# Will this change to a Trainium2 kernel pass its check?

The kernel runs 3 model parts in a row (lintf, moonenc, read2) on the 8 cores of one Trainium2 chip. It is written with Tile and Bass and kept as a source tree under src/, which a build step joins into one file. The check builds it, runs it in the instruction-level simulator with the race detector on, and compares the outputs with a reference. The source before the change passes.

## The change

~~~diff
--- a/src/common/arena.py
+++ b/src/common/arena.py
@@ -3,11 +3,11 @@
 SIZE = {BF: 2, F32: 4}
 REGIONS = {
     "const": (0, 6400),
-    "mail": (6400, 3136),
-    "moon": (9536, 66560),
-    "table": (76096, 55296),
-    "flip": (131392, 55296),
-    "live": (186688, 26144),
+    "mail": (6400, 3392),
+    "moon": (9792, 66560),
+    "table": (76352, 55296),
+    "flip": (131648, 55296),
+    "live": (186944, 25888),
 }
 TOTAL = 212832
 BANKS, PAIRED = 8, 4
--- a/src/lintf/attend.py
+++ b/src/lintf/attend.py
@@ -1,4 +1,4 @@
-from src.common import norms
+from src.common import norms, warm
 from src.common.core import whole
 from src.lintf import fold, mix, norm1, qkv, scores
 def run(k, t):
@@ -13,6 +13,7 @@
 def tensor(k, t):
     for i in range(3):
         norm1.flip(k, t, i)
+        warm.inline(k, 5, 2)
     fold.sums(k, t)
     norm1.flip(k, t, 3)
     qkv.tokens_ready(k, 0)
@@ -38,8 +39,8 @@
 def scalar(k, t):
     for i in range(6):
         norm1.evacuate(k, t, i)
-        if i in (1, 2):
-            for n in (0, 1) if i == 1 else (2, 3):
+        if i in (0, 1):
+            for n in (0, 1) if i == 0 else (2, 3):
                 fold.weights(k, t, n)
     qkv.scalar(k, t)
     for n in range(6, 12):
@@ -49,7 +50,7 @@
 def vector(k, t):
     for i in range(7):
         norm1.stats(k, t, i)
-        if i == 5:
+        if i == 3:
             for n in range(4, 8):
                 fold.weights(k, t, n)
             fold.biases(k, t)
@@ -65,11 +66,11 @@
     done[(k.scaled, 6)] += [t.h]
     done[(k.flip, 8)] = [t.h, c.ident, t.mix, b[0], b[1], b[2], b[3]]
     done[(k.flip_a, 8)] = [t.hT, b[0], b[1], b[2], b[3], t.mixT]
-    done[(k.e1, 2)] = [t.w_qkv, c.early, c.bias, c.early_f, c.b_v, t.row, t.rows, b[6], b[7]]
+    done[(k.e1, 2)] = [t.w_qkv, c.early, c.bias, c.early_f, c.b_v, t.b_v2, b[6], b[7]]
     done[(k.e2, 4)] = [t.w_qkv, t.w_g, c.early_f]
     done[(k.e3, 4)] = [t.w_qkv, t.w_g, c.early_f]
     done[(k.mm, 4)] = [t.hT, t.w_g, b[0], b[1], b[4], b[5]]
-    done[(k.val, 2)] = [t.hT, t.w_g, c.ones, t.rows, b[2], b[6]]
+    done[(k.val, 2)] = [t.hT, t.w_g, c.ones, t.b_v2, b[2], b[6]]
     done[(k.low, 4)] = [c.bias]
     done[(k.exp, 4)] = [t.elu]
     done[(k.top, 4)] = [t.elu, t.qT, t.kT, c.bias, b[0], b[1], b[4], b[5]]
--- a/src/lintf/fold.py
+++ b/src/lintf/fold.py
@@ -17,10 +17,24 @@
     nc, c = k.nc, k.const
     nc.vector.wait_ge(k.e1, 1)
     nc.vector.tensor_tensor(c.bias[:, 0:2], k.banks[7][:, 0:2], c.early_f[:, 16:18], op=Alu.add)
-    nc.vector.tensor_tensor(t.row[:, 0, :], k.banks[6][:1, :128], c.b_v[:], op=Alu.add)
+    nc.vector.tensor_tensor(t.b_v2[:], k.banks[6][:1, :128], c.b_v[:], op=Alu.add)
     nc.vector.drain()
-    nc.vector.tensor_scalar_add(c.bias[:, 2:4], c.bias[:, 0:2], 1.0)
-    nc.vector.tensor_copy(t.rows[:, 0, :], t.row[:, 0, :])
-    nc.vector.drain()
-    nc.vector.tensor_tensor(t.rows[:, 1, :], t.row[:, 0, :], t.rows[:, 0, :], op=Alu.subtract).then_inc(k.e1, 1)
+    nc.vector.tensor_scalar_add(c.bias[:, 2:4], c.bias[:, 0:2], 1.0).then_inc(k.e1, 1)
+def up(k, t):
+    nc, c = k.nc, k.const
+    gain = constants.column(k, "lintf_g_m")
+    for m in range(4):
+        for n in range(KT):
+            put = nc.tensor.matmul(k.banks[5][:, m:m + 1], t.w_up[:, n, 128 * m:128 * m + 128], c.late[:, 8 + n:9 + n], start=n == 0, stop=n == KT - 1)
+    put.then_inc(k.e1, 1)
+    nc.vector.wait_ge(k.e1, 1)
+    nc.vector.tensor_tensor(t.b_up[:], k.banks[5][:, 0:4], constants.column(k, "lintf_b_mup"), op=Alu.add).then_inc(k.e2, 1)
+    nc.gpsimd.wait_ge(k.e1, 1)
+    for n in range(KT):
+        nc.gpsimd.tensor_scalar(t.w_up[:, n, :], t.w_up[:, n, :], gain[:, n:n + 1], None, op0=Alu.mult).then_inc(k.e0, 1)
+def up_uses(k, t, done):
+    c = k.const
+    done[(k.e0, KT)] = [t.w_up, c.late_f]
+    done[(k.e1, 1)] = [t.w_up, c.late, k.banks[5]]
+    done[(k.e2, 1)] = [t.b_up, c.cols, k.banks[5]]
 
--- a/src/lintf/layer.py
+++ b/src/lintf/layer.py
@@ -1,12 +1,18 @@
 from src.common import exchange
-from src.common.core import BF
-from src.lintf import attend, mlp, outproj
+from src.common.core import BF, whole
+from src.lintf import attend, fold, mlp, outproj
 from src.lintf import finish as last
 def attend_and_share(k, t):
     with exchange.open_(k, 1, t.mixA) as cc:
         attend.run(k, t)
         gain = exchange.scatter(cc, 0, t.mixA[:], t.mixT[:].rearrange("p s i a -> p s (i a)"), "R p S t -> S p R t")
         exchange.arrived(cc, 0, gain, t.mixA)
+def fold_up(k, t):
+    done = {}
+    with k.tc.tile_critical(name="lintf_fold", done=done):
+        fold.up(k, t)
+        fold.up_uses(k, t, done)
+        whole(done)
 def project_and_share(k, t):
     with exchange.open_(k, 5, *t.h2A) as cc:
         outproj.run(k, t)
--- a/src/lintf/mlp.py
+++ b/src/lintf/mlp.py
@@ -1,4 +1,3 @@
-from src.common import constants
 from src.common.core import Act, whole
 from src.lintf.config import TILES
 ORDER = (2, 0, 3, 1)
@@ -17,8 +16,7 @@
     k.nc.scalar.wait_ge(k.mm, n + 1)
     src = k.banks[n][:, :384].rearrange("p (r i a) -> p r i a", r=4, i=TILES)
     dst = t.hidT[:, m, :, 64 * c:64 * c + 64].rearrange("p i (r a) -> p r i a", r=4)
-    bias = constants.column(k, "lintf_b_mup")
-    k.nc.scalar.activation(dst, src, Act.Gelu_apprx_tanh, bias=bias[:, m:m + 1]).then_inc(k.mm_a, 1)
+    k.nc.scalar.activation(dst, src, Act.Gelu_apprx_tanh, bias=t.b_up[:, m:m + 1]).then_inc(k.mm_a, 1)
 def down(k, t, n):
     i, c = n // 2, n % 2
     if n < 4:
@@ -48,7 +46,7 @@
             down(k, t, n)
             keep(k, t, n)
         done[(k.mm, 8)] = [*t.h2A, t.w_up, *b]
-        done[(k.mm_a, 8)] = [t.hidT, k.const.cols, *b]
+        done[(k.mm_a, 8)] = [t.hidT, t.b_up, *b]
         done[(k.pv, 12)] = [t.hidT, t.w_dn, *b[:4]]
         for i in range(TILES):
             done[(k.pv_a, i + 1)] = [t.yp[i]]
--- a/src/lintf/outproj.py
+++ b/src/lintf/outproj.py
@@ -1,4 +1,4 @@
-from src.common import constants, flips, norms, warm
+from src.common import flips, norms, warm
 from src.common.core import Alu, whole
 from src.lintf.config import EPS, KT, OWN
 FLIP_BANKS = (2, 3)
@@ -32,16 +32,11 @@
     for g in range(2):
         flips.flip(k, FLIP_BANKS[g], [t.h2[:, n::KT] for n in range(4 * g, 4 * g + 4)], OWN).then_inc(k.flip, 1)
 def keep(k, t):
-    nc = k.nc
-    gain, bias = constants.column(k, "lintf_g_m"), constants.column(k, "lintf_b_m")
-    nc.scalar.wait_ge(k.flip, 1)
-    nc.vector.wait_ge(k.flip, 2)
-    for g, engine in enumerate((nc.scalar, nc.vector)):
-        for n in range(4 * g, 4 * g + 4):
-            put = flips.gain_out(engine, t.h2T[n // 2][:, n % 2, :], k.half(FLIP_BANKS[g])[:, (n - 4 * g) * OWN:(n - 4 * g + 1) * OWN],
-                                 gain[:, n:n + 1], bias[:, n:n + 1])
-            if n % 2:
-                put.then_inc((k.flip_a, k.flip_d)[g], 1)
+    for c in range(4):
+        engine, event = ((k.nc.scalar, k.flip_a), (k.nc.vector, k.flip_d))[c // 2]
+        engine.wait_ge(k.flip, 1 + c // 2)
+        src = k.half(FLIP_BANKS[c // 2])[:, 2 * OWN * (c % 2):2 * OWN * (c % 2) + 2 * OWN].rearrange("p (n t) -> p n t", n=2)
+        flips.copy_out(engine, t.h2T[c][:], src).then_inc(event, 1)
 def run(k, t):
     done, c, b = {}, k.const, k.banks
     with k.tc.tile_critical(name="lintf_project", done=done):
@@ -56,7 +51,7 @@
         done[(k.mm_d, 2)] = [t.xr, t.res, b[0], b[1]]
         done[(k.e0, 1)] = [t.res, t.h2, k.norm.root, k.norm.shift]
         done[(k.flip, 2)] = [t.h2, c.ident, b[2], b[3], b[4]]
-        done[(k.flip_a, 1)], done[(k.flip_a, 2)] = [t.h2T[0]], [t.h2T[1], c.late_f, b[2]]
-        done[(k.flip_d, 1)], done[(k.flip_d, 2)] = [t.h2T[2]], [t.h2T[3], c.late_f, b[3]]
+        done[(k.flip_a, 1)], done[(k.flip_a, 2)] = [t.h2T[0]], [t.h2T[1], b[2]]
+        done[(k.flip_d, 1)], done[(k.flip_d, 2)] = [t.h2T[2]], [t.h2T[3], b[3]]
         whole(done)
 
--- a/src/lintf/plan.py
+++ b/src/lintf/plan.py
@@ -8,10 +8,10 @@
         ("h", "table", 30720, (128, 3, 1024), BF),
         ("elu", "table", 36864, (128, 4, 384), F32),
         ("w_g", "table", 43008, (128, 3, 8, 128), BF),
-        ("row", "table", 49152, (1, 1, 128), F32),
-        ("rows", "table", 49664, (1, 2, 128), BF),
+        ("b_v2", "table", 49664, (1, 128), BF),
         ("w_o", "flip", 0, (128, 8, 1024), BF),
         ("w_up", "flip", 16384, (128, 8, 512), BF),
+        ("b_up", "flip", 54272, (128, 4), F32),
         ("w_dn", "flip", 24576, (128, 4, 1024), BF),
         *((f"h2A{c}", "flip", 32768 + 3072 * c, (128, 8, 2, 96), BF) for c in range(4)),
         ("hidT", "flip", 45056, (128, 4, 6, 128), BF),
@@ -23,7 +23,7 @@
         ("va", "live", 12288, (128, 6, 2, 65), BF),
         ("mix", "live", 13856, (128, 6, 128), BF),
         ("mixT", "mail", 0, (128, 8, 6, 16), BF),
-        ("mixA", "live", 19616, (128, 8, 96), BF),
+        ("mixA", "mail", 1856, (128, 8, 96), BF),
         ("res", "live", 13856, (96, 1024), F32),
         *((f"h2T{c}", "mail", 384 * c, (128, 2, 96), BF) for c in range(4)),
         ("xr", "live", 21152, (96, 1024), BF),
@@ -38,9 +38,8 @@
 def first_loads(t, ins):
     x = ins["lintf_x"]
     loads = [(t.x[i], t.x[i][:], x[128 * i:128 * i + 128, :]) for i in range(6)]
-    for j, n in enumerate(("w_q", "w_k", "w_v")):
-        loads.append((t.w_qkv, t.w_qkv[:, j], ins["lintf_" + n].rearrange("(p k) n -> p k n", p=128)))
-    return loads
+    qkv = [(t.w_qkv, t.w_qkv[:, j], ins["lintf_" + n].rearrange("(p k) n -> p k n", p=128)) for j, n in enumerate(("w_q", "w_k", "w_v"))]
+    return loads[:3] + qkv + loads[3:]
 def later_loads(t, ins):
     loads = []
     for w, n, order, parts in ((t.w_o, "w_o", "(k p)", 4), (t.w_up, "w_mup", "(p k)", 2), (t.w_dn, "w_mdown", "(k p)", 2)):
--- a/src/lintf/qkv.py
+++ b/src/lintf/qkv.py
@@ -17,8 +17,7 @@
         out, at = ps[:, i * 128:i * 128 + 128], (3 * c + i) * 128
         for n in range(KT):
             nc.tensor.matmul(out, t.hT[:, n, at:at + 128], t.w_g[:, 2, n, :], start=n == 0, stop=False)
-        for j in range(2):
-            put = nc.tensor.matmul(out, k.const.ones[:1, :], t.rows[:, j, :], start=False, stop=j == 1)
+        put = nc.tensor.matmul(out, k.const.ones[:1, :], t.b_v2[:], start=False, stop=True)
     put.then_inc(k.val, 1)
 def low(k, t, n):
     k.nc.vector.wait_ge(k.mm, n + 1)
--- a/src/moonenc/enter.py
+++ b/src/moonenc/enter.py
@@ -52,7 +52,7 @@
 def run(k, t, l, rows, beside=None):
     done, c, b = {}, k.const, k.banks
     with k.tc.tile_critical(name=f"moon_enter{l}", done=done):
-        norm.run(k, t, rows[:, :WIDTH], "moonenc_g_a", l, 0, 0, 0, 6 if beside else 17, beside)
+        norm.run(k, t, rows[:, :WIDTH], "moonenc_g_a", l, 0, 0, 0, 1 if beside else 17, beside)
         norm.ready(k, 0, 0)
         project(k, t, l, 0)
         project(k, t, l, 1)
--- a/src/schedule.py
+++ b/src/schedule.py
@@ -25,8 +25,9 @@
     small = lintf_plan.own_loads(lt, ins, pid) + constants.late_loads(k.const, ins) + moonenc_plan.angle_loads(mt, ins, pid)
     n = weights.run("load_small", n, small)
     lintf.attend_and_share(k, lt)
-    warm.run(k, 3, 9)
+    warm.run(k, 3, 5)
     constants.turn_late(k)
+    lintf.fold_up(k, lt)
     lintf.project_and_share(k, lt)
     warm.run(k, 4, 10)
     up, dn = moonenc_plan.mlp_loads(mt, ins, 0)[:2], moonenc_plan.mlp_loads(mt, ins, 0)[2:]
~~~

## Review

The change moves arena regions and lintf tiles, so the first question is where each lintf tile lies in src/lintf/plan.py.

~~~text
$ cat -n src/lintf/plan.py | sed -n '1,70p'
1	import concourse.bass as bass
2	from src.common.core import BF, F32
3	def place(k):
4	    t = k.arena.place_all("lintf", [
5	        *((f"x{i}", "table", 2048 * i, (128, 1024), BF) for i in range(6)),
6	        ("hT", "table", 12288, (128, 8, 768), BF),
7	        ("w_qkv", "table", 24576, (128, 3, 8, 128), BF),
8	        ("h", "table", 30720, (128, 3, 1024), BF),
9	        ("elu", "table", 36864, (128, 4, 384), F32),
10	        ("w_g", "table", 43008, (128, 3, 8, 128), BF),
11	        ("row", "table", 49152, (1, 1, 128), F32),
12	        ("rows", "table", 49664, (1, 2, 128), BF),
13	        ("w_o", "flip", 0, (128, 8, 1024), BF),
14	        ("w_up", "flip", 16384, (128, 8, 512), BF),
15	        ("w_dn", "flip", 24576, (128, 4, 1024), BF),
16	        *((f"h2A{c}", "flip", 32768 + 3072 * c, (128, 8, 2, 96), BF) for c in range(4)),
17	        ("hidT", "flip", 45056, (128, 4, 6, 128), BF),
18	        ("qT", "flip", 51200, (128, 768), BF),
19	        ("kT", "flip", 52736, (128, 768), BF),
20	        ("part", "flip", 0, (96, 8, 1024), BF),
21	        ("sT", "live", 0, (128, 2, 2688), BF),
22	        *((f"yp{i}", "live", 2048 * i, (128, 1024), BF) for i in range(6)),
23	        ("va", "live", 12288, (128, 6, 2, 65), BF),
24	        ("mix", "live", 13856, (128, 6, 128), BF),
25	        ("mixT", "mail", 0, (128, 8, 6, 16), BF),
26	        ("mixA", "live", 19616, (128, 8, 96), BF),
27	        ("res", "live", 13856, (96, 1024), F32),
28	        *((f"h2T{c}", "mail", 384 * c, (128, 2, 96), BF) for c in range(4)),
29	        ("xr", "live", 21152, (96, 1024), BF),
30	        ("h2", "live", 19616, (96, 1024), BF),
31	        *((f"y0_{c}", "flip", 16384 + 1024 * c, (96, 512), BF) for c in range(2)),
32	    ])
33	    t.x = [getattr(t, f"x{i}") for i in range(6)]
34	    t.y0 = [t.y0_0, t.y0_1]
35	    t.h2A, t.h2T = [t.h2A0, t.h2A1, t.h2A2, t.h2A3], [t.h2T0, t.h2T1, t.h2T2, t.h2T3]
36	    t.yp = [getattr(t, f"yp{i}") for i in range(6)]
37	    return t
38	def first_loads(t, ins):
39	    x = ins["lintf_x"]
40	    loads = [(t.x[i], t.x[i][:], x[128 * i:128 * i + 128, :]) for i in range(6)]
41	    for j, n in enumerate(("w_q", "w_k", "w_v")):
42	        loads.append((t.w_qkv, t.w_qkv[:, j], ins["lintf_" + n].rearrange("(p k) n -> p k n", p=128)))
43	    return loads
44	def later_loads(t, ins):
45	    loads = []
46	    for w, n, order, parts in ((t.w_o, "w_o", "(k p)", 4), (t.w_up, "w_mup", "(p k)", 2), (t.w_dn, "w_mdown", "(k p)", 2)):
47	        src = ins["lintf_" + n].rearrange(f"{order} n -> p k n", p=128)
48	        step = src.shape[1] // parts
49	        loads += [(w, w[:, c * step:(c + 1) * step, :], src[:, c * step:(c + 1) * step, :]) for c in range(parts)]
50	    return loads
51	def own_loads(t, ins, pid):
52	    return [(t.xr, t.xr[16 * i:16 * i + 16, :], ins["lintf_x"][bass.ds(pid * 16 + 128 * i, 16), :]) for i in range(6)]
~~~

The plan puts mixA in live at 19616, kT in flip at 52736 with 1536 bytes, so the new b_up at 54272 begins at the end of kT. Which tiles of other stages lie in live (now 25888 bytes), mail and flip, and do any end past 25888 or over b_up or mixA?

~~~text
$ grep -rnE '"(live|mail|flip)", ' src
src/common/core.py:7:    "flip", "flip_a", "flip_d",
src/moonenc/plan.py:15:        ("pT", "live", 0, (128, 2, 6, 384), BF),
src/moonenc/plan.py:16:        ("turn", "live", 0, (96, 4, 8, 16, 2), F32),
src/moonenc/plan.py:17:        ("out", "live", 4096, (52, 8, 3, 96), BF),
src/moonenc/plan.py:18:        ("vB", "live", 4608, (52, 768), BF),
src/moonenc/plan.py:19:        ("gT", "live", 0, (128, 13, 96), BF),
src/moonenc/plan.py:20:        ("got", "live", 9216, (128, 8, 3, 96), BF),
src/moonenc/plan.py:21:        ("kB", "live", 13824, (128, 768), BF),
src/moonenc/plan.py:22:        ("qB", "live", 15360, (128, 768), BF),
src/moonenc/plan.py:23:        ("V", "live", 16896, (128, 6, 53), BF),
src/moonenc/plan.py:24:        ("mix", "live", 17536, (128, 6, 52), BF),
src/moonenc/plan.py:25:        ("mixT", "live", 18176, (52, 8, 96), BF),
src/moonenc/plan.py:26:        ("hd_k", "live", 17952, (96, 8, 52), BF),
src/moonenc/plan.py:27:        ("hd_q", "live", 18784, (96, 8, 52), BF),
src/moonenc/plan.py:28:        ("mixA", "live", 19712, (52, 8, 96), BF),
src/moonenc/plan.py:29:        ("h", "live", 21248, (96, 416), BF),
src/moonenc/plan.py:30:        ("hT", "live", 22080, (128, 4, 96), BF),
src/moonenc/plan.py:31:        ("x", "live", 22848, (96, 416), F32),
src/moonenc/plan.py:32:        ("nm", "live", 24512, (128, 6), BF),
src/moonenc/plan.py:33:        ("inv", "live", 24544, (128, 6), F32),
src/moonenc/plan.py:34:        ("tab", "live", 24576, (96, 2, 16, 2), F32),
src/moonenc/plan.py:35:        ("raw", "live", 24832, (96, 2, 16), BF),
src/moonenc/plan.py:36:        ("y1", "live", 21248, (96, 416), BF),
src/read2/plan.py:6:        *((f"wide{q}", "flip", 9216 * q, (128, 4, 1024), BF) for q in range(PAIRS)),
src/read2/plan.py:7:        *((f"last{q}", "flip", 9216 * q + 8192, (128, 512), BF) for q in range(PAIRS)),
src/read2/plan.py:11:        ("o", "mail", 0, (128, 576), BF),
src/read2/plan.py:19:        ("xT", "mail", 1664, (128, 5, 16), BF),
src/read2/plan.py:20:        ("xA", "mail", 1856, (128, 8, 5, 16), BF),
src/read2/plan.py:23:        ("yT", "mail", 0, (128, 8, 5, 16), BF),
src/read2/plan.py:26:        ("zT", "mail", 1664, (128, 5, 16), BF),
src/read2/plan.py:27:        ("hA", "mail", 1856, (128, 8, 5, 16), BF),
src/read2/plan.py:33:        ("st", "mail", 1824, (128, 2), F32),
src/read2/plan.py:41:        ("res", "mail", 0, (128, 576), BF),
src/lintf/plan.py:13:        ("w_o", "flip", 0, (128, 8, 1024), BF),
src/lintf/plan.py:14:        ("w_up", "flip", 16384, (128, 8, 512), BF),
src/lintf/plan.py:15:        ("w_dn", "flip", 24576, (128, 4, 1024), BF),
src/lintf/plan.py:16:        *((f"h2A{c}", "flip", 32768 + 3072 * c, (128, 8, 2, 96), BF) for c in range(4)),
src/lintf/plan.py:17:        ("hidT", "flip", 45056, (128, 4, 6, 128), BF),
src/lintf/plan.py:18:        ("qT", "flip", 51200, (128, 768), BF),
src/lintf/plan.py:19:        ("kT", "flip", 52736, (128, 768), BF),
(52 lines in all)
~~~

last5 in src/read2/plan.py starts at 9216*q + 8192, so it can lie over b_up. What does src/lintf/fold.py hold before the change, on which engine do fold.weights and fold.biases run, and what increments e1?

~~~text
$ cat -n src/lintf/fold.py | sed -n '1,40p'
1	from src.common import constants, flips
2	from src.common.core import Alu
3	from src.lintf.config import KT
4	def weights(k, t, n):
5	    engine, event = (k.nc.scalar, k.e2) if n < 4 else (k.nc.vector, k.e3)
6	    gain = constants.column(k, "lintf_g_a")
7	    flips.gain_out(engine, t.w_g[:, :, n, :], t.w_qkv[:, :, n, :], gain[:, n:n + 1]).then_inc(event, 1)
8	def sums(k, t):
9	    nc = k.nc
10	    for j in range(2):
11	        for n in range(KT):
12	            nc.tensor.matmul(k.banks[7][:, j:j + 1], t.w_qkv[:, j, n, :], k.const.early[:, 8 + n:9 + n], start=n == 0, stop=n == KT - 1)
13	    for n in range(KT):
14	        put = nc.tensor.matmul(k.banks[6][:1, :128], k.const.early[:, 8 + n:9 + n], t.w_qkv[:, 2, n, :], start=n == 0, stop=n == KT - 1)
15	    put.then_inc(k.e1, 1)
16	def biases(k, t):
17	    nc, c = k.nc, k.const
18	    nc.vector.wait_ge(k.e1, 1)
19	    nc.vector.tensor_tensor(c.bias[:, 0:2], k.banks[7][:, 0:2], c.early_f[:, 16:18], op=Alu.add)
20	    nc.vector.tensor_tensor(t.row[:, 0, :], k.banks[6][:1, :128], c.b_v[:], op=Alu.add)
21	    nc.vector.drain()
22	    nc.vector.tensor_scalar_add(c.bias[:, 2:4], c.bias[:, 0:2], 1.0)
23	    nc.vector.tensor_copy(t.rows[:, 0, :], t.row[:, 0, :])
24	    nc.vector.drain()
25	    nc.vector.tensor_tensor(t.rows[:, 1, :], t.row[:, 0, :], t.rows[:, 0, :], op=Alu.subtract).then_inc(k.e1, 1)
~~~

In src/lintf/attend.py, in which order do the tensor, scalar and vector streams run fold and norm1 work, and what do the done lists cover?

~~~text
$ cat -n src/lintf/attend.py | sed -n '1,80p'
1	from src.common import norms
2	from src.common.core import whole
3	from src.lintf import fold, mix, norm1, qkv, scores
4	def run(k, t):
5	    done = {}
6	    with k.tc.tile_critical(name="lintf_attend", done=done):
7	        tensor(k, t)
8	        scalar(k, t)
9	        vector(k, t)
10	        k.nc.gpsimd.memset(t.va[:], 1.0).then_inc(k.e0, 1)
11	        finish(k, t, done)
12	        whole(done)
13	def tensor(k, t):
14	    for i in range(3):
15	        norm1.flip(k, t, i)
16	    fold.sums(k, t)
17	    norm1.flip(k, t, 3)
18	    qkv.tokens_ready(k, 0)
19	    qkv.project(k, t, 0, 0)
20	    norm1.flip(k, t, 4)
21	    qkv.project(k, t, 0, 1)
22	    norm1.flip(k, t, 5)
23	    qkv.values(k, t, 0)
24	    qkv.tokens_ready(k, 1)
25	    qkv.project(k, t, 1, 0)
26	    qkv.project(k, t, 1, 1)
27	    for n in range(4):
28	        scores.multiply(k, t, n)
29	    qkv.values(k, t, 1)
30	    for n in range(4, 12):
31	        scores.multiply(k, t, n)
32	    mix.weigh(k, t, 0)
33	    for n in range(12, 18):
34	        scores.multiply(k, t, n)
35	    mix.flip(k, t, 0)
36	    mix.weigh(k, t, 1)
37	    mix.flip(k, t, 1)
38	def scalar(k, t):
39	    for i in range(6):
40	        norm1.evacuate(k, t, i)
41	        if i in (1, 2):
42	            for n in (0, 1) if i == 1 else (2, 3):
43	                fold.weights(k, t, n)
44	    qkv.scalar(k, t)
45	    for n in range(6, 12):
46	        scores.keep(k, t, n)
47	    mix.keep(k, t, 0)
48	    mix.keep(k, t, 1)
49	def vector(k, t):
50	    for i in range(7):
51	        norm1.stats(k, t, i)
52	        if i == 5:
53	            for n in range(4, 8):
54	                fold.weights(k, t, n)
55	            fold.biases(k, t)
56	    qkv.vector(k, t)
57	    for n in (*range(6), *range(12, 18)):
58	        scores.keep(k, t, n)
59	        if n == 5:
60	            mix.divide(k, t, 0)
61	    mix.divide(k, t, 1)
62	def finish(k, t, done):
63	    c, b = k.const, k.banks
64	    norms.finish(k, done, 6, *t.x)
65	    done[(k.scaled, 6)] += [t.h]
66	    done[(k.flip, 8)] = [t.h, c.ident, t.mix, b[0], b[1], b[2], b[3]]
67	    done[(k.flip_a, 8)] = [t.hT, b[0], b[1], b[2], b[3], t.mixT]
68	    done[(k.e1, 2)] = [t.w_qkv, c.early, c.bias, c.early_f, c.b_v, t.row, t.rows, b[6], b[7]]
69	    done[(k.e2, 4)] = [t.w_qkv, t.w_g, c.early_f]
70	    done[(k.e3, 4)] = [t.w_qkv, t.w_g, c.early_f]
71	    done[(k.mm, 4)] = [t.hT, t.w_g, b[0], b[1], b[4], b[5]]
72	    done[(k.val, 2)] = [t.hT, t.w_g, c.ones, t.rows, b[2], b[6]]
73	    done[(k.low, 4)] = [c.bias]
74	    done[(k.exp, 4)] = [t.elu]
75	    done[(k.top, 4)] = [t.elu, t.qT, t.kT, c.bias, b[0], b[1], b[4], b[5]]
76	    done[(k.e0, 1)] = [t.va]
77	    done[(k.val_a, 2)] = [t.va, b[2], b[6]]
78	    done[(k.score, 18)] = [t.qT, t.kT, b[3], b[4], b[5], b[7]]
79	    done[(k.score_a, 6)] = [t.sT, b[3], b[4], b[5], b[7]]
80	    done[(k.score_d, 12)] = [t.sT, c.mask, b[3], b[4], b[5], b[7]]
~~~

The schedule places turn_late before the lintf projection, so fold_up follows it. The change reads c.late, c.late_f and a column lintf_g_m in fold.up. What does src/common/constants.py place in const, and which loads fill late?

~~~text
$ cat -n src/common/constants.py | sed -n '1,80p'
1	from concourse.masks import make_identity
2	from src.common.core import Alu, BF, F32
3	COLUMNS = {
4	    "lintf_b_mup": (4, 128),
5	    "read2_g_m": (5, 128), "read2_g_out": (5, 128),
6	}
7	ROWS = sum(n for n, _ in COLUMNS.values())
8	STRAIGHT = {
9	    "lintf_g_a": (8, 128), "lintf_b_a": (8, 128), "lintf_b_q": (1, 128), "lintf_b_k": (1, 128),
10	    "lintf_g_m": (8, 128), "lintf_b_m": (8, 128),
11	    "moonenc_g_a": (8, 104), "moonenc_g_m": (8, 104),
12	}
13	FIRST = 4
14	WIDE = sum(n for n, _ in STRAIGHT.values())
15	def place(k):
16	    return k.arena.place_all("const", [
17	        ("ident", "const", 0, (128, 128), BF),
18	        ("mask", "const", 256, (128, 128), BF),
19	        ("ones", "const", 512, (128, 128), BF),
20	        ("raw", "const", 768, (ROWS, 128), BF),
21	        ("cols", "const", 1024, (128, ROWS), F32),
22	        ("early", "const", 1088, (128, 18), BF),
23	        ("late", "const", 1152, (128, WIDE - 18), BF),
24	        ("early_f", "const", 1216, (128, 18), F32),
25	        ("late_f", "const", 1312, (128, WIDE - 18), F32),
26	        ("bias", "const", 1440, (128, 4), F32),
27	        ("b_v", "const", 1472, (1, 128), BF),
28	        ("b_o", "const", 1728, (1, 1024), BF),
29	        ("b_mdown", "const", 3776, (1, 1024), BF),
30	    ])
31	def column(k, name, first=0):
32	    at = 0
33	    for other, (n, _) in COLUMNS.items():
34	        if other == name:
35	            return k.const.cols[:, at + first:at + n]
36	        at += n
37	    at = 0
38	    for other, (n, _) in STRAIGHT.items():
39	        if other == name:
40	            early = at < 18
41	            return (k.const.early_f if early else k.const.late_f)[:, at - 18 * (not early) + first:at - 18 * (not early) + n]
42	        at += n
43	    raise KeyError(name)
44	def straight(ins, names, tile):
45	    loads, at = [], 0
46	    for name in names:
47	        n, p = STRAIGHT[name]
48	        src = ins[name]
49	        layers = [src[l] for l in range(src.shape[0])] if len(src.shape) == 2 else [src]
50	        each = n // len(layers)
51	        for one in layers:
52	            loads.append((tile, tile[:p, at:at + each], one.rearrange("(p k) -> p k", k=each)))
53	            at += each
54	    return loads
55	def bias_row(ins, t, row):
56	    return (getattr(t, row), getattr(t, row)[:], ins["lintf_" + row].rearrange("(o n) -> o n", o=1))
57	def early_loads(t, ins):
58	    return straight(ins, list(STRAIGHT)[:FIRST], t.early) + [bias_row(ins, t, "b_v")]
59	def late_loads(t, ins):
60	    loads, at = straight(ins, list(STRAIGHT)[FIRST:], t.late), 0
61	    for name, (n, width) in COLUMNS.items():
62	        src = ins[name]
63	        full = src.shape[0] // width
64	        loads.append((t.raw, t.raw[at:at + full, :width], src[:full * width].rearrange("(n p) -> n p", p=width)))
65	        if full < n:
66	            rest = src.shape[0] - full * width
67	            for copy in range(width // rest):
68	                loads.append((t.raw, t.raw[at + full:at + n, copy * rest:(copy + 1) * rest], src[full * width:].rearrange("(o p) -> o p", o=1)))
69	        at += n
70	    return loads + [bias_row(ins, t, row) for row in ("b_o", "b_mdown")]
71	def prepare(k):
72	    nc, t = k.nc, k.const
73	    nc.gpsimd.memset(t.ident[:], 0.0)
74	    make_identity(nc, t.ident[:], nomemset=True)
75	    nc.gpsimd.memset(t.late[:], 0.0)
76	    nc.gpsimd.memset(t.ones[:], 1.0)
77	    nc.scalar.copy(t.early_f[:], t.early[:])
78	    nc.gpsimd.memset(t.mask[:], 1.0)
79	    nc.gpsimd.affine_select(out=t.mask[:], in_=t.mask[:], compare_op=Alu.is_ge, fill=0.0, base=0,
80	                            pattern=[[1, 128]], channel_multiplier=-1)
~~~

The columns late[:, 8:16] hold lintf_b_m and late_f[:, 0:8] holds lintf_g_m by those lines. The question is now what stats(3) and flip(2) need from vector and scalar, since biases moves to i == 3 and waits for sums behind flip(2).

~~~text
$ cat -n src/lintf/norm1.py | sed -n '1,60p'
1	from src.common import flips, norms
2	from src.lintf.config import EPS, KT, TILES
3	def stats(k, t, i):
4	    if i < TILES:
5	        norms.stats(k, i, t.x[i][:], 128, EPS)
6	    if i >= 1:
7	        norms.shift(k, i - 1, 128)
8	        if i >= 4:
9	            k.nc.gpsimd.wait_ge(k.flip, i - 3)
10	        norms.scale(k, i - 1, t.h[:, (i - 1) % 3, :], t.x[i - 1][:], 128, k.nc.gpsimd)
11	def flip(k, t, i):
12	    k.nc.tensor.wait_ge(k.scaled, i + 1)
13	    if i >= 4:
14	        k.nc.tensor.wait_ge(k.flip_a, i - 3)
15	    flips.flip(k, i % 4, [t.h[:, i % 3, n::KT] for n in range(KT)], 128).then_inc(k.flip, 1)
16	def evacuate(k, t, i):
17	    k.nc.scalar.wait_ge(k.flip, i + 1)
18	    src = k.half(i % 4).rearrange("p (n t) -> p n t", n=KT)
19	    flips.copy_out(k.nc.scalar, t.hT[:, :, 128 * i:128 * i + 128], src).then_inc(k.flip_a, 1)
~~~

fold.biases raises e1 to 2 at its end, and the readers of bias, b_v2 and w_g were not in those lines. Which waits in src/lintf/qkv.py guard values, project, low and top, and which counts do they use?

~~~text
$ cat -n src/lintf/qkv.py | sed -n '1,70p'
1	from src.common.core import Act, Alu
2	from src.lintf.config import HEAD, KT
3	BANKS = ((4, 5, 6), (0, 1, 2))
4	def tokens_ready(k, c):
5	    k.nc.tensor.wait_ge(k.flip_a, 3 * c + 3)
6	    k.nc.tensor.wait_ge(k.e2, 4)
7	    k.nc.tensor.wait_ge(k.e3, 4)
8	def project(k, t, c, which):
9	    ps = k.banks[BANKS[c][which]]
10	    for n in range(KT):
11	        put = k.nc.tensor.matmul(ps[:, :384], t.w_g[:, which, n, :], t.hT[:, n, c * 384:c * 384 + 384], start=n == 0, stop=n == KT - 1)
12	    put.then_inc(k.mm, 1)
13	def values(k, t, c):
14	    nc, ps = k.nc, k.banks[BANKS[c][2]]
15	    nc.tensor.wait_ge(k.e1, 2)
16	    for i in range(3):
17	        out, at = ps[:, i * 128:i * 128 + 128], (3 * c + i) * 128
18	        for n in range(KT):
19	            nc.tensor.matmul(out, t.hT[:, n, at:at + 128], t.w_g[:, 2, n, :], start=n == 0, stop=False)
20	        for j in range(2):
21	            put = nc.tensor.matmul(out, k.const.ones[:1, :], t.rows[:, j, :], start=False, stop=j == 1)
22	    put.then_inc(k.val, 1)
23	def low(k, t, n):
24	    k.nc.vector.wait_ge(k.mm, n + 1)
25	    k.nc.vector.tensor_scalar(t.elu[:, n, :], k.banks[BANKS[n // 2][n % 2]][:, :384],
26	                              k.const.bias[:, n % 2:n % 2 + 1], 0.0,
27	                              op0=Alu.add, op1=Alu.min).then_inc(k.low, 1)
28	def exp(k, t, n):
29	    k.nc.scalar.wait_ge(k.low, n + 1)
30	    k.nc.scalar.activation(t.elu[:, n, :], t.elu[:, n, :], Act.Exp).then_inc(k.exp, 1)
31	def top(k, t, n):
32	    dst, c = (t.qT, t.kT)[n % 2], n // 2
33	    k.nc.vector.wait_ge(k.exp, n + 1)
34	    k.nc.vector.scalar_tensor_tensor(dst[:, c * 384:c * 384 + 384], k.banks[BANKS[c][n % 2]][:, :384],
35	                                     k.const.bias[:, 2 + n % 2:3 + n % 2], t.elu[:, n, :],
36	                                     op0=Alu.add, op1=Alu.max).then_inc(k.top, 1)
37	def keep_values(k, t, c):
38	    nc = k.nc
39	    nc.scalar.wait_ge(k.e0, 1)
40	    nc.scalar.wait_ge(k.val, c + 1)
41	    src = k.banks[BANKS[c][2]][:, :384].rearrange("p (i h e) -> p i h e", i=3, h=2)
42	    nc.scalar.copy(t.va[:, 3 * c:3 * c + 3, :, :HEAD], src).then_inc(k.val_a, 1)
43	def vector(k, t):
44	    for n in range(5):
45	        if n < 4:
46	            low(k, t, n)
47	        if n >= 1:
48	            top(k, t, n - 1)
49	def scalar(k, t):
50	    for c in range(2):
51	        exp(k, t, 2 * c)
52	        exp(k, t, 2 * c + 1)
53	        keep_values(k, t, c)
~~~

biases at i == 3 waits for sums, which follows flip(2) and so scaled 3. Which engines carry the rsq, shift and scale steps in src/common/norms.py, and does scale(2) need any later vector step?

~~~text
$ cat -n src/common/norms.py | sed -n '1,75p'
1	from src.common.core import Act, Alu, F32
2	def place(k):
3	    return k.arena.place_all("norm", [
4	        ("st", "const", 5824, (128, 6, 2, 6), F32),
5	        ("mv", "const", 6112, (128, 6, 2), F32),
6	        ("root", "const", 6176, (128, 6), F32),
7	        ("shift", "const", 6208, (128, 6), F32),
8	        ("power", "const", 6240, (128, 1), F32),
9	    ])
10	def prepare(k):
11	    k.nc.vector.memset(k.norm.power[:], -0.5)
12	def piece(k, n, c, x, rows):
13	    k.nc.vector.bn_stats(k.norm.st[:rows, n, c, :], x)
14	def gather(k, n, parts, rows, eps):
15	    nc, t = k.nc, k.norm
16	    nc.vector.drain()
17	    nc.vector.bn_aggr(t.mv[:rows, n, :], t.st[:rows, n, :parts, :])
18	    nc.vector.drain()
19	    nc.vector.tensor_scalar_add(t.root[:rows, n:n + 1], t.mv[:rows, n, 1:2], eps).then_inc(k.stat, 1)
20	    nc.gpsimd.wait_ge(k.stat, n + 1)
21	    nc.gpsimd.tensor_tensor(t.root[:rows, n:n + 1], t.root[:rows, n:n + 1], t.power[:rows, :], op=Alu.pow).then_inc(k.rsq, 1)
22	def stats(k, n, x, rows, eps):
23	    width = x.shape[-1]
24	    parts = 2 if width > 512 else 1
25	    step = width // parts
26	    for c in range(parts):
27	        piece(k, n, c, x[:, c * step:(c + 1) * step], rows)
28	    gather(k, n, parts, rows, eps)
29	def shift(k, n, rows):
30	    nc, t = k.nc, k.norm
31	    nc.vector.wait_ge(k.rsq, n + 1)
32	    nc.vector.scalar_tensor_tensor(
33	        t.shift[:rows, n:n + 1], t.mv[:rows, n, 0:1], -1.0, t.root[:rows, n:n + 1], op0=Alu.mult, op1=Alu.mult
34	    ).then_inc(k.shift, 1)
35	def scale(k, n, h, x, rows, engine):
36	    nc, t = k.nc, k.norm
37	    root, minus = t.root[:rows, n:n + 1], t.shift[:rows, n:n + 1]
38	    if engine is nc.vector:
39	        engine.drain()
40	    else:
41	        engine.wait_ge(k.shift, n + 1)
42	    if engine is nc.scalar:
43	        engine.activation(h, x, Act.Identity, bias=minus, scale=root).then_inc(k.scaled, 1)
44	    else:
45	        engine.tensor_scalar(h, x, root, minus, op0=Alu.mult, op1=Alu.add).then_inc(k.scaled, 1)
46	def finish(k, done, count, *tensors):
47	    t = k.norm
48	    done[(k.stat, count)] = [t.st, t.mv, t.root, t.power, *tensors]
49	    done[(k.rsq, count)] = [t.root, t.power]
50	    done[(k.shift, count)] = [t.mv, t.root, t.shift]
51	    done[(k.scaled, count)] = [t.root, t.shift, *tensors]
~~~

scale(2) waits for shift(2), and stats(3) issues it before biases. stats(4) and stats(5) drain after the moved biases, so top reads bias ordered. In src/lintf/outproj.py, which waits protect h2T and the banks 2 and 3, now that keep copies two blocks of OWN columns at a time?

~~~text
$ cat -n src/lintf/outproj.py | sed -n '1,65p'
1	from src.common import constants, flips, norms, warm
2	from src.common.core import Alu, whole
3	from src.lintf.config import EPS, KT, OWN
4	FLIP_BANKS = (2, 3)
5	def multiply(k, t):
6	    for c in range(2):
7	        cols = slice(512 * c, 512 * c + 512)
8	        for r in range(8):
9	            k.nc.tensor.matmul(k.banks[c][:OWN, :], t.mixA[:, r, :], t.w_o[:, r, cols], start=r == 0, stop=False)
10	        k.nc.tensor.matmul(k.banks[c][:OWN, :], k.const.ones[:1, :OWN], k.const.b_o[:, cols], start=False, stop=True).then_inc(k.mm, 1)
11	        if c == 0:
12	            k.nc.tensor.nop().then_inc(k.pace, 1)
13	def residual(k, t):
14	    for c in range(2):
15	        cols = slice(512 * c, 512 * c + 512)
16	        k.nc.vector.wait_ge(k.mm, c + 1)
17	        k.nc.vector.tensor_tensor(t.res[:, cols], k.banks[c][:OWN, :], t.xr[:, cols], op=Alu.add).then_inc(k.mm_d, 1)
18	        k.nc.vector.drain()
19	        norms.piece(k, 0, c, t.res[:, cols], OWN)
20	def normalize(k, t):
21	    nc, n = k.nc, k.norm
22	    norms.gather(k, 0, 2, OWN, EPS)
23	    norms.shift(k, 0, OWN)
24	    norms.scale(k, 0, t.h2[:, :512], t.res[:, :512], OWN, nc.scalar)
25	    nc.vector.drain()
26	    nc.vector.tensor_scalar(t.h2[:, 512:], t.res[:, 512:], n.root[:OWN, 0:1], n.shift[:OWN, 0:1],
27	                            op0=Alu.mult, op1=Alu.add).then_inc(k.e0, 1)
28	def flip(k, t):
29	    nc = k.nc
30	    nc.tensor.wait_ge(k.scaled, 1)
31	    nc.tensor.wait_ge(k.e0, 1)
32	    for g in range(2):
33	        flips.flip(k, FLIP_BANKS[g], [t.h2[:, n::KT] for n in range(4 * g, 4 * g + 4)], OWN).then_inc(k.flip, 1)
34	def keep(k, t):
35	    nc = k.nc
36	    gain, bias = constants.column(k, "lintf_g_m"), constants.column(k, "lintf_b_m")
37	    nc.scalar.wait_ge(k.flip, 1)
38	    nc.vector.wait_ge(k.flip, 2)
39	    for g, engine in enumerate((nc.scalar, nc.vector)):
40	        for n in range(4 * g, 4 * g + 4):
41	            put = flips.gain_out(engine, t.h2T[n // 2][:, n % 2, :], k.half(FLIP_BANKS[g])[:, (n - 4 * g) * OWN:(n - 4 * g + 1) * OWN],
42	                                 gain[:, n:n + 1], bias[:, n:n + 1])
43	            if n % 2:
44	                put.then_inc((k.flip_a, k.flip_d)[g], 1)
45	def run(k, t):
46	    done, c, b = {}, k.const, k.banks
47	    with k.tc.tile_critical(name="lintf_project", done=done):
48	        multiply(k, t)
49	        residual(k, t)
50	        normalize(k, t)
51	        warm.inline(k, 4, 10)
52	        flip(k, t)
53	        keep(k, t)
54	        norms.finish(k, done, 1, t.res)
55	        done[(k.mm, 2)] = [t.mixA, t.w_o, c.ones, c.b_o, b[0], b[1]]
56	        done[(k.mm_d, 2)] = [t.xr, t.res, b[0], b[1]]
57	        done[(k.e0, 1)] = [t.res, t.h2, k.norm.root, k.norm.shift]
58	        done[(k.flip, 2)] = [t.h2, c.ident, b[2], b[3], b[4]]
59	        done[(k.flip_a, 1)], done[(k.flip_a, 2)] = [t.h2T[0]], [t.h2T[1], c.late_f, b[2]]
60	        done[(k.flip_d, 1)], done[(k.flip_d, 2)] = [t.h2T[2]], [t.h2T[3], c.late_f, b[3]]
61	        whole(done)
~~~

Which pages under docs/ describe how done counts, shared semaphores and clears of tile_critical sections are ordered, as fold_up reuses e0, e1 and e2?

~~~text
$ grep -rnE 'done=|tile_critical' docs
(library or docs, not printed)
~~~

The grep has hits between lines 118 and 165 of docs/trainium-docs/programming-models/02-tile.md; counts there run from a section's entry. Do those lines say how entry waits, reads and WAR on overlaps are handled with done?

~~~text
$ cat -n docs/trainium-docs/programming-models/02-tile.md | sed -n '114,166p'
(library or docs, not printed)
~~~

Lines 114 to 166 say that with done= Tile holds an instruction of the body back until what came before on its tensors is finished, that accesses to aliases (tensors which alloc_sbuf_tensor_at placed on shared bytes under different names) are ordered outside bodies and at their edges, and that the counts of listed semaphores start at entry; last5 aliases b_up. No printed line opens a hazard. Two things stay open: the tolerance of the comparison, and the release of mixT as a send source before h2T, which the change does not edit.

## Verdict

1. Memory: mixA takes mail 1856 + 1536 = 3392, the new size; mixT and h2T end at 1536. The largest live tile read ends at 24832 + 64 = 24896, below 25888. b_up starts where kT ends, 52736 + 1536 = 54272. Its alias last5 starts there too; with done=, Tile orders accesses to tensors that alloc_sbuf_tensor_at placed on shared bytes under different names, outside bodies and at their edges (02-tile.md). xA and hA alias mixA likewise.
2. Biases at i == 3: sums follows flip(2), which needs scaled 3; stats(3) has issued shift(2) before, and scale(2) on gpsimd has no flip wait. No cycle.
3. The drain dropped after bias[:, 2:4]: gather in stats(4) and stats(5) drains before top reads it. b_v2 is drained before e1 reaches 2, for which values waits.
4. fold_up: PE reads unscaled w_up, then e1; vector and gpsimd wait for e1 before reading bank 5 and overwriting w_up. w_up is listed under e0 = 8 and e1 = 1 and is released when both are reached; e2 = 1 releases b_up. Counts start at section entry.
5. keep: scalar copies bank 2 after flip 1, vector bank 3 after flip 2; gain and bias are now in w_up and b_up, with matching (p k) columns.
6. Warm on bank 5: project restarts bank 5 on PE.
7. The weightiest risk is bfloat16 rounding of b_v2 and w_up. Tolerance was not seen, so it stays open, but likely passes. The mixT send release was also not shown.

Forecast: passes.

## The check

~~~text
tile_stack_lintf_moonenc_read2.py: 44 modules, 1818 lines
Relative error of output 0 in the simulator: 3.289e-03
Relative error of output 1 in the simulator: 3.937e-03
Relative error of output 2 in the simulator: 1.011e-02
1 passed
~~~

## What the pass rests on

The check passed, with relative errors 3.289e-03, 3.937e-03 and 1.011e-02 for outputs 0, 1 and 2. fold.up reads w_up on the tensor engine and overwrites it in place on gpsimd, with one wait for e1 between. Does the race detector report these accesses when that wait is taken away?

In fold.up the tensor engine reads the unscaled w_up for b_up, and gpsimd then multiplies w_up by lintf_g_m in place. Tile adds no wait between instructions of a tile_critical body, so nc.gpsimd.wait_ge(k.e1, 1) is the order read there from the last matmul to the overwrite. Without it the section still reaches its listed counts and should build, but the gpsimd write to w_up is unordered with the matmul reads of w_up, and the run should end with a RaceCondition.

~~~diff
--- a/src/lintf/fold.py
+++ b/src/lintf/fold.py
@@ -29,7 +29,6 @@
     put.then_inc(k.e1, 1)
     nc.vector.wait_ge(k.e1, 1)
     nc.vector.tensor_tensor(t.b_up[:], k.banks[5][:, 0:4], constants.column(k, "lintf_b_mup"), op=Alu.add).then_inc(k.e2, 1)
-    nc.gpsimd.wait_ge(k.e1, 1)
     for n in range(KT):
         nc.gpsimd.tensor_scalar(t.w_up[:, n, :], t.w_up[:, n, :], gain[:, n:n + 1], None, op0=Alu.mult).then_inc(k.e0, 1)
 def up_uses(k, t, done):
~~~

Data race: the build should succeed, and the race detector should report a RaceCondition on lintf_w_up between the gpsimd tensor_scalar write and the tensor engine's matmul read in fold.up.

~~~text
tile_stack_lintf_moonenc_read2.py: 44 modules, 1817 lines
E   concourse.bass_interp.WorkerRaceCondition: Worker process crashed during simulation: 1 (exit code 1), 2 (exit code 1), 4 (exit code 1), 5 (exit code 1), 7 (exit code 1)
E   Worker 1 raised bass_rust.RaceCondition: Single-core race (core 0)
E   WRITE(timed_kernel/lintf_w_up_125) without proper synchronization with prior op READ(timed_kernel/lintf_w_up_125) which is PE instruction #238, but this WRITE is only synchronized with PE instructions through #235.
E   Prior Instruction I-929 :  PE Matmult wait:S[load0]>=64 out=[dt.float32@bank5_set:[[512, 128], [1, 1]]] in=[dt.bfloat16@timed_kernel/const_late_100_set+8:[[32, 128], [1, 1]], dt.bfloat16@timed_kernel/lintf_w_up_125_set:[[4096, 128], [1, 128]]] start_tensor_calc=True stop_tensor_calc=False tile_size=(128, 128) tile_position=(0, 0)  layer=timed_kernel
E   Current Instruction I-963 :  PL TensorScalarPtr wait:S[Pool_88]>=7 out=[dt.bfloat16@timed_kernel/lintf_w_up_125_set:[[4096, 128], [1, 512]]] in=[dt.bfloat16@timed_kernel/lintf_w_up_125_set:[[4096, 128], [1, 512]], dt.float32@timed_kernel/const_late_f_102_set:[[32, 128], [1, 1]]] op0=AluOpType.mult reverse0=False op1=AluOpType.bypass reverse1=False apply_transpose=False is_tensor_scalar_addr=False is_scalar_tensor_tensor=False is_tensor_tensor_scan=False negate_second_output=False  update:S[e0]++1 layer=timed_kernel
E   Prior READ AP: PhysicalAccessPattern(ap=[[4096, 128], [1, 128]], offset=0, dtype=dt.bfloat16, dynamic_ap_info=None, memref='timed_kernel/lintf_w_up_125', memsetref='timed_kernel/lintf_w_up_125_set', shape_register=None, bass_ap=None)
E   Current WRITE AP: PhysicalAccessPattern(ap=[[4096, 128], [1, 512]], offset=0, dtype=dt.bfloat16, dynamic_ap_info=None, memref='timed_kernel/lintf_w_up_125', memsetref='timed_kernel/lintf_w_up_125_set', shape_register=None, bass_ap=None)
E   Shadow view of prior READ:515
E   Shadow view of current WRITE:577
E   Prior Instruction Traceback:
E     File "test_sim_stack_lintf_moonenc_read2.py", line 1161, in test_tile_stack_lintf_moonenc_read2
E       _rtest()
E     File "test_sim_stack_lintf_moonenc_read2.py", line 867, in test_tile_stack_lintf_moonenc_read2
E       _ret = tile_stack_lintf_moonenc_read2_kernel(tc, ins, outs)
E     File "src/main.py:13, in tile_stack_lintf_moonenc_read2_kernel
E       schedule__run(tc, ins, outs)
E     File "src/schedule.py:14, in schedule__run
E       schedule__program(k, lt, mt, rt, ins, outs)
E     File "src/schedule.py:30, in schedule__program
E       lintf_layer__fold_up(k, lt)
E     File "src/lintf/layer.py:13, in lintf_layer__fold_up
E       lintf_fold__up(k, t)
E     File "src/lintf/fold.py:28, in lintf_fold__up
E       put = nc.tensor.matmul(k.banks[5][:, m:m + 1], t.w_up[:, n, 128 * m:128 * m + 128], c.late[:, 8 + n:9 + n], start=n == 0, stop=n == lintf_config__KT - 1)
E   Current Instruction Traceback:
E     File "test_sim_stack_lintf_moonenc_read2.py", line 1161, in test_tile_stack_lintf_moonenc_read2
E       _rtest()
E     File "test_sim_stack_lintf_moonenc_read2.py", line 867, in test_tile_stack_lintf_moonenc_read2
E       _ret = tile_stack_lintf_moonenc_read2_kernel(tc, ins, outs)
E     File "src/main.py:13, in tile_stack_lintf_moonenc_read2_kernel
E       schedule__run(tc, ins, outs)
E     File "src/schedule.py:14, in schedule__run
E       schedule__program(k, lt, mt, rt, ins, outs)
E     File "src/schedule.py:30, in schedule__program
E       lintf_layer__fold_up(k, lt)
E     File "src/lintf/layer.py:13, in lintf_layer__fold_up
E       lintf_fold__up(k, t)
E     File "src/lintf/fold.py:33, in lintf_fold__up
E       nc.gpsimd.tensor_scalar(t.w_up[:, n, :], t.w_up[:, n, :], gain[:, n:n + 1], None, op0=common_core__Alu.mult).then_inc(k.e0, 1)
E   caused by RuntimeError: in instruction I-963: OpDebugInfo(OpDebugInfoData { op_name: None, tensorizer_id: None, filename: Some("tile_stack_lintf_moonenc_read2.py"), lineno: Some(344), bass_funcname: Some("lintf_fold__up"), kernel_name: Some("test_tile_stack_lintf_moonenc_read2:timed_kernel"), 
E   (The other workers' errors are in this exception's `raised`, and on stderr.)
1 failed
~~~

## Why

In src/lintf/fold.py, fold.up has the tensor engine read w_up for b_up before gpsimd multiplies w_up in place by lintf_g_m. The last matmul increments e1, for which gpsimd waits before writing. By docs/trainium-docs/programming-models/02-tile.md, Tile puts no waits among the instructions of a tile_critical body. With the wait the check passed; with only that line removed, worker 1 raised RaceCondition: the write was synchronized with PE instructions only through #235, the read being #238. The runs do not isolate the rest of the change, such as mixA in mail or the earlier fold.biases.

In these runs, gpsimd's overwrite of w_up held with a semaphore wait after the tensor engine's reads and failed without it; norm1.stats, before and after the change, likewise has gpsimd wait on flip before it reuses a slot of h.

Read before the verdict: src/lintf/plan.py:1-70, src/lintf/fold.py:1-40, src/lintf/attend.py:1-80, src/common/constants.py:1-80, src/lintf/norm1.py:1-60, src/lintf/qkv.py:1-70, src/common/norms.py:1-75, src/lintf/outproj.py:1-65, docs/trainium-docs/programming-models/02-tile.md:114-166.
